# Will this change to a Trainium2 kernel pass its check?

The kernel runs 3 model parts in a row (pe, gru, lumina) on the 8 cores of one Trainium2 chip. It is written with Tile and Bass and kept as a source tree under src/, which a build step joins into one file. The check builds it, runs it in the instruction-level simulator with the race detector on, and compares the outputs with a reference. The source before the change passes.

## The change

~~~diff
--- a/src/common/consts.py
+++ b/src/common/consts.py
@@ -3,7 +3,7 @@
 from src.common.names import ALU, BF, F32, P
 ROWS = (
     ("k_mats", 0, (P, 4, P), BF, "start", "end"),
-    ("k_minus", 1024, (P, P), F32, "start", "end"),
+    ("k_minus", 1024, (P, P), BF, "start", "end"),
     ("k_neghalf", 3200, (P, 1), F32, "start", "end"),
     ("k_eps", 3232, (P, 4), F32, "start", "end"),
 )
@@ -19,7 +19,7 @@
 def load(k, batch):
     nc, sb = k.nc, k.sb
     packed = nc.inline_tensor(tables(), name="const_tables")
-    minus = nc.inline_tensor((-np.eye(P)).astype(np.float32), name="const_minus")
+    minus = nc.inline_tensor((-np.eye(P)).astype(ml_dtypes.bfloat16), name="const_minus")
     batch.load(nc.scalar, sb.k_mats[:, :, :].rearrange("p a b -> p (a b)"), packed[:, :])
     batch.load(nc.scalar, sb.k_minus[:, :], minus[:, :])
     nc.gpsimd.memset(sb.k_neghalf[:, :], -0.5)
--- a/src/common/rope.py
+++ b/src/common/rope.py
@@ -23,25 +23,19 @@
             cols = ps[:, 4 * i * P : (4 * i + angles.shape[1]) * P]
             self.copied = k.act.mark(nc.scalar.copy(out, cols.rearrange("p (t c b) -> p t c b", c=8, b=16)))
 class Turn:
-    cos = sin = done = turned = None
-def rotate(k, raw, raw_mark, n, cos, sin, bank, bank_free, t1, t2, before, outs, adder):
+    turned = sin = done = None
+def rotate(k, raw, raw_mark, n, cos, sin, bank, bank_free, t1, t2, outs):
     nc, sb, r = k.nc, k.sb, Turn()
-    r.adder = adder
     ps = sb.bank(bank)[:, 0:n]
-    for line in (k.pe, k.pool):
-        line.after(*raw_mark)
+    k.pe.after(*raw_mark)
     k.pe.after(*bank_free)
     r.turned = k.pe.mark(nc.tensor.matmul(ps, lhsT=sb.k_turn[:, :], rhs=raw, start=True, stop=True))
-    if before:
-        k.pool.after(before.adder, before.done)
-        k.dve.after(before.adder, before.done)
-    r.cos = k.pool.mark(nc.gpsimd.tensor_mul(t1, raw, cos))
+    k.dve.after(*raw_mark)
+    nc.vector.tensor_mul(t1, raw, cos)
     k.dve.after(k.pe, r.turned)
-    r.sin = k.dve.mark(nc.vector.tensor_mul(t2, ps, sin))
-    adder.after(k.pool, r.cos)
-    adder.after(k.dve, r.sin)
+    r.sin = k.dve.chain(nc.vector.tensor_mul(t2, ps, sin))
     for rows, dst in outs:
-        inst = adder.e.tensor_tensor(out=dst, in0=t1[rows], in1=t2[rows], op=ALU.add)
-        r.done = k.pool.chain(inst) if adder is k.pool else k.dve.mark(inst)
+        inst = nc.vector.tensor_tensor(out=dst, in0=t1[rows], in1=t2[rows], op=ALU.add)
+    r.done = k.dve.mark(inst)
     return r
 
--- a/src/lumina/mod.py
+++ b/src/lumina/mod.py
@@ -22,15 +22,16 @@
     for c in range(KC):
         inst = nc.tensor.matmul(sb.bank(BANK)[:, j : j + 1], lhsT=w[:, c, at * P : (at + 1) * P], rhs=sb.l_silu[:, c : c + 1], start=(c == 0), stop=(c == KC - 1))
     return inst
-def columns(k, silu, first, count):
-    for j in range(first, first + count):
+def columns(k, silu, blocks):
+    for j in blocks:
         inst = chunk(k, j, silu)
     return k.pe.mark(inst)
 def send(k, mark):
     nc, sb = k.nc, k.sb
     k.dve.after(k.pe, mark)
-    k.pool.after(k.dve, k.dve.mark(nc.vector.tensor_add(sb.l_modown[:, :], sb.bank(BANK)[:, 0:9], vectors.col(k, "lumina_b_mod", 0, 9))))
+    k.pool.after(k.dve, read := k.dve.mark(nc.vector.tensor_add(sb.l_modown[:, :], sb.bank(BANK)[:, 0:9], vectors.col(k, "lumina_b_mod", 0, 9))))
     k.x.gather("mod", sb.l_mod[:, :, :], sb.l_modown[:, :])
+    return read
 def gains(k):
     nc, sb = k.nc, k.sb
     k.x.arrived(k.dve, "mod")
--- a/src/lumina/plan.py
+++ b/src/lumina/plan.py
@@ -42,7 +42,7 @@
     ("l_PT", V0 + 35328, (P, 3, 2, 256), BF, "l_att", "l_att"),
     ("l_lnr", V0 + 38400, (P, 2, 256), F32, "l_att", "l_att"),
     ("l_rl", V0 + 40448, (P, 2, 256), F32, "l_att", "l_att"),
-    ("l_m2", V0 + 42496, (P, 6), F32, "l_att", "l_att"),
+    ("l_m2", V0 + 42496, (P, 6), BF, "l_att", "l_att"),
     ("l_mix", V0 + 42528, (P, 2, 256), BF, "l_att", "l_wo"),
     ("l_send", V0 + 43552, (P, 8, 12, 32), BF, "l_wo", "l_down"),
     ("l_x2", V0 + 18432, (P, 12, 32), F32, "l_wo", "l_down"),
--- a/src/lumina/project.py
+++ b/src/lumina/project.py
@@ -58,6 +58,6 @@
         if i == 1:
             v = values(k, 1, h)
         k.dve.after(k.act, tables)
-        turns[i] = rope.rotate(k, sb.l_qg[:, i], (k.dve, normed[i]), TOKENS, sb.l_cosT[:, :], sb.l_sinT[:, :], i, (k.dve, normed[i]), sb.l_t1[:, i], sb.l_t2[:, i], None, plan[i][1], k.dve)
+        turns[i] = rope.rotate(k, sb.l_qg[:, i], (k.dve, normed[i]), TOKENS, sb.l_cosT[:, :], sb.l_sinT[:, :], i, (k.dve, normed[i]), sb.l_t1[:, i], sb.l_t2[:, i], plan[i][1])
     return turns, v
 
--- a/src/pe/attention.py
+++ b/src/pe/attention.py
@@ -60,11 +60,7 @@
         k.x.scatter(f"mix{j}", sb.pe_mixall[:, :, own : own + each], sb.pe_mix[:, :, own : own + each])
 def run(k, p):
     s = State()
-    last = len(CHUNKS) - 1
-    for i in range(len(CHUNKS)):
-        for which in range(2):
-            k.pe.after(p.turns[i, which].adder, p.turns[i, which].done)
-    k.pe.after(k.dve, p.values[last])
+    k.pe.after(k.dve, p.values[len(CHUNKS) - 1])
     k.pe.after(k.pool, p.blank)
     tables.use(k, tables.ATTENTION)
     maxes = [call for job in JOBS for call in max_units(k, s, job)]
--- a/src/pe/first.py
+++ b/src/pe/first.py
@@ -3,7 +3,7 @@
 from src.pe.config import CHUNKS, TILES, columns
 LAST = {3: 0, 7: 1, 9: 2}
 ROTATE = {8: 0, 10: 1, 12: 2}
-ANGLES = {6: 0, 9: 1, 11: 2}
+ANGLES = {5: 0, 7: 1, 8: 2}
 IDLE = {1: 3, 2: 3, 3: 3, 7: 2, 9: 2}
 def blank(k):
     nc, sb = k.nc, k.sb
@@ -41,7 +41,7 @@
             angles.add(k, [(sb.pe_angn[:, a, c[0] : c[0] + c[1]], columns(out, c)) for a, out in enumerate((sb.pe_cosT, sb.pe_sinT))])
         i = ROTATE.get(t)
         if i is not None:
-            project.turn(k, p, i, CHUNKS[i], angles.copied, k.dve if i == 2 else k.pool)
+            project.turn(k, p, i, CHUNKS[i], angles.copied)
             project.values(k, p, i, CHUNKS[i], marks[i][2], bias)
         i = LAST.get(t - 1)
         if i is not None:
--- a/src/pe/layer.py
+++ b/src/pe/layer.py
@@ -29,8 +29,7 @@
     for key, out, in_ in (*load.output_weights(k), *load.up_weights(k), *load.down_weights(k)[:4]):
         k.stream.push(key, out, in_)
     projected = first.run(k, loads)
-    for which in range(2):
-        k.sp.after(projected.turns[2, which].adder, projected.turns[2, which].done)
+    k.sp.after(k.dve, projected.turns[2, 1].done)
     load.own_rows(k, loads.own)
     for key, out, in_ in load.down_weights(k)[4:]:
         k.stream.push(key, out, in_, [(k.dve, k.norms.rows[TILES - 1])])
@@ -47,13 +46,14 @@
     def idle(i):
         if i == 0:
             k.pe.after(k.dve, s.divided[2, 1])
-            k.mod = mod.columns(k, silu, 0, 9)
+            mod.columns(k, silu, (6, 7))
+            warm(k, 6, 4)
         else:
-            warm(k, 6, 8)
-            mod.send(k, k.mod)
+            k.mod = mod.columns(k, silu, (8, 0, 1, 2, 3, 4, 5))
+            warm(k, 6, 4)
     h2 = output.run(k, x_mark, s, idle)
     tables.use(k, tables.GELU)
-    act, x2_mark = mlp.up(k, h2)
+    act, x2_mark = mlp.up(k, h2, (mod.BANK, mod.send(k, k.mod)))
     tables.use(k, tables.GATES)
     for line in (k.act, k.dve):
         k.x.departed(line, k.x.sent)
--- a/src/pe/mlp.py
+++ b/src/pe/mlp.py
@@ -5,7 +5,7 @@
 HC = HIDDEN // P
 BANKS = (0, 1, 2, 3, 6, 7, 4, 5)
 BANKS_ROWS = (4, 7)
-def up(k, ready):
+def up(k, ready, busy):
     nc, sb = k.nc, k.sb
     act = {}
     for line, mark in ready:
@@ -15,6 +15,7 @@
         if j % 4 == 0:
             k.stream.wait(k.pe, f"w_up{j // 4}")
         k.pe.after(k.act, act.get(j - 8))
+        k.pe.after(k.dve, busy[1] if BANKS[j % 8] == busy[0] else None)
         for c in range(KC):
             inst = nc.tensor.matmul(ps, lhsT=sb.w_up[:, j // 4, c, (j % 4) * P : (j % 4 + 1) * P], rhs=sb.pe_h2[:, c], start=(c == 0), stop=(c == KC - 1))
         k.act.after(k.pe, k.pe.mark(inst))
--- a/src/pe/plan.py
+++ b/src/pe/plan.py
@@ -27,7 +27,7 @@
     ("pe_PT0", A0, (P, 10, 512), BF, "att", "att"),
     ("pe_PT1", A0 + 10240, (P, 10, 512), BF, "att", "att"),
     ("pe_m2", A0 + 20480, (P, 2, 4, 2), F32, "att", "att"),
-    ("pe_m1", A0 + 20608, (P, 2, 4), F32, "att", "att"),
+    ("pe_m1", A0 + 20608, (P, 2, 4), BF, "att", "att"),
     ("pe_ln", A0 + 20672, (P, 512), F32, "att", "att"),
     ("pe_rl", A0 + 22720, (P, 512), F32, "att", "att"),
     ("pe_mix", A0 + 24768, (P, 8, 160), BF, "att", "wo"),
--- a/src/pe/project.py
+++ b/src/pe/project.py
@@ -53,23 +53,21 @@
     for which, bank in enumerate((BANK_Q, BANK_K)):
         k.act.after(k.pe, marks[which])
         before = s.turns.get((i - 1, which))
-        if before:
-            k.act.after(k.pool, before.cos)
+        k.act.after(k.dve, before.sin if before else None)
         s.raw[i, which] = k.act.mark(
             k.nc.scalar.activation(out=k.sb.pe_qb[:, which, 0:n], in_=k.sb.bank(bank)[:, 0:n], func=ACT.Identity, bias=k.sb.v_cqk[:, which : which + 1], scale=1.0)
         )
-def turn(k, s, i, chunk, tables, adder):
+def turn(k, s, i, chunk, tables):
     sb = k.sb
     _, _, t0, n, _, _ = chunk
     cols = slice(t0, t0 + n)
-    k.pool.after(k.act, tables)
     k.dve.after(k.act, tables)
     for which, dst in enumerate((sb.pe_qa, sb.pe_ka)):
         outs = [(slice(0, 64), dst[0:64, 0, cols]), (slice(64, 128), dst[0:64, 1, cols])]
         before = s.turns.get((i - 1, which))
         s.turns[i, which] = rope.rotate(
             k, sb.pe_qb[:, which, 0:n], (k.act, s.raw[i, which]), n, sb.pe_cosT[:, cols], sb.pe_sinT[:, cols], BANKS_TURN[which],
-            (k.dve, before.sin if before else None), sb.pe_t1[:, which, 0:n], sb.pe_t2[:, which, 0:n], before, outs, adder,
+            (k.dve, before.sin if before else None), sb.pe_t1[:, which, 0:n], sb.pe_t2[:, which, 0:n], outs,
         )
 def values(k, s, i, chunk, mark, bias):
     nc, sb = k.nc, k.sb
~~~

## Review

Nothing has been printed yet beyond the diff, which changes tile types, rotation engines, the order of modulation columns and several waits. Which files and line counts does src/ hold, so that each changed function can be followed to its callers?

~~~text
$ wc -l src/*
    1 src/NAME
  206 src/build.py
   34 src/common/arena.py
   30 src/common/consts.py
   26 src/common/exchange.py
   29 src/common/lines.py
    7 src/common/names.py
   43 src/common/norm.py
   19 src/common/results.py
   46 src/common/rope.py
   13 src/common/sections.py
   49 src/common/softmax.py
   23 src/common/stream.py
    6 src/common/tables.py
   57 src/common/vectors.py
    4 src/common/warm.py
    5 src/gru/config.py
   30 src/gru/layer.py
   18 src/gru/load.py
   21 src/gru/output.py
   23 src/gru/plan.py
   27 src/gru/state.py
   98 src/gru/steps.py
   44 src/lumina/attention.py
   10 src/lumina/config.py
   64 src/lumina/enter.py
   31 src/lumina/layer.py
   22 src/lumina/load.py
   51 src/lumina/mlp.py
   38 src/lumina/mod.py
   45 src/lumina/output.py
   68 src/lumina/plan.py
   62 src/lumina/project.py
   19 src/lumina/reduce.py
   35 src/main.py
   88 src/pe/attention.py
   13 src/pe/config.py
   51 src/pe/first.py
   63 src/pe/layer.py
   32 src/pe/load.py
   60 src/pe/mlp.py
   42 src/pe/norm.py
   49 src/pe/output.py
   45 src/pe/plan.py
   84 src/pe/project.py
   34 src/schedule.py
 1865 total
~~~

The list shows each source file with its length, with rope.py at 46 lines and lines.py at 29. What do the mark, after and chain methods of the line objects in lines.py do, since the changed rotation depends on them?

~~~text
$ cat -n src/common/lines.py | sed -n '1,29p'
1	class Line:
2	    def __init__(self, tc, engine, name):
3	        self.e, self.name = engine, name
4	        self.sem = tc.alloc_semaphore(f"line_{name}")
5	        self.n = 0
6	        self.seen = {}
7	    def mark(self, inst):
8	        inst.then_inc(self.sem, 1)
9	        self.n += 1
10	        return self.n
11	    def chain(self, inst):
12	        value = self.mark(inst)
13	        self.after(self, value)
14	        return value
15	    def after(self, line, value):
16	        if value and self.seen.get(line.name, 0) < value:
17	            self.e.wait_ge(line.sem, value)
18	            self.seen[line.name] = value
19	class Batch:
20	    def __init__(self, tc, name):
21	        self.name, self.sem, self.n = name, tc.alloc_semaphore(f"batch_{name}"), 0
22	    def load(self, engine, out, in_):
23	        engine.dma_start(out=out, in_=in_).then_inc(self.sem, 16)
24	        self.n += 16
25	        return self
26	    def done(self, line):
27	        if line.seen.get(self.name, 0) < self.n:
28	            line.e.wait_ge(self.sem, self.n)
29	            line.seen[self.name] = self.n
~~~

The file list gave lengths alone. Which engine and wait order does the unchanged rotate in rope.py use, and how does the angles code there mark its copies?

~~~text
$ cat -n src/common/rope.py | sed -n '1,46p'
1	from src.common.names import ALU, P
2	class Tables:
3	    def __init__(self, wide, bank):
4	        self.wide, self.bank, self.turned, self.copied = wide, bank, 0, 0
5	    def add(self, k, jobs):
6	        nc, sb = k.nc, k.sb
7	        k.pool.after(k.pe, self.turned)
8	        for i, (angles, _) in enumerate(jobs):
9	            n = angles.shape[1]
10	            for h in range(2):
11	                src = angles.unsqueeze(3).broadcast_to([P, n, 32, 2])
12	                spread = k.pool.mark(nc.gpsimd.tensor_copy(self.wide[:, 4 * i : 4 * i + n, h], src))
13	        k.pe.after(k.pool, spread)
14	        k.pe.after(k.act, self.copied)
15	        ps = sb.bank_bf(self.bank)
16	        for i, (angles, _) in enumerate(jobs):
17	            for t in range(angles.shape[1]):
18	                src = self.wide[:, 4 * i + t].rearrange("p h i two -> p (h i two)")
19	                inst = nc.tensor.transpose(ps[:, (4 * i + t) * P : (4 * i + t + 1) * P], src, sb.k_ident[:, :])
20	        self.turned = k.pe.mark(inst)
21	        k.act.after(k.pe, self.turned)
22	        for i, (angles, out) in enumerate(jobs):
23	            cols = ps[:, 4 * i * P : (4 * i + angles.shape[1]) * P]
24	            self.copied = k.act.mark(nc.scalar.copy(out, cols.rearrange("p (t c b) -> p t c b", c=8, b=16)))
25	class Turn:
26	    cos = sin = done = turned = None
27	def rotate(k, raw, raw_mark, n, cos, sin, bank, bank_free, t1, t2, before, outs, adder):
28	    nc, sb, r = k.nc, k.sb, Turn()
29	    r.adder = adder
30	    ps = sb.bank(bank)[:, 0:n]
31	    for line in (k.pe, k.pool):
32	        line.after(*raw_mark)
33	    k.pe.after(*bank_free)
34	    r.turned = k.pe.mark(nc.tensor.matmul(ps, lhsT=sb.k_turn[:, :], rhs=raw, start=True, stop=True))
35	    if before:
36	        k.pool.after(before.adder, before.done)
37	        k.dve.after(before.adder, before.done)
38	    r.cos = k.pool.mark(nc.gpsimd.tensor_mul(t1, raw, cos))
39	    k.dve.after(k.pe, r.turned)
40	    r.sin = k.dve.mark(nc.vector.tensor_mul(t2, ps, sin))
41	    adder.after(k.pool, r.cos)
42	    adder.after(k.dve, r.sin)
43	    for rows, dst in outs:
44	        inst = adder.e.tensor_tensor(out=dst, in0=t1[rows], in1=t2[rows], op=ALU.add)
45	        r.done = k.pool.chain(inst) if adder is k.pool else k.dve.mark(inst)
46	    return r
~~~

Lines 7 to 17 of lines.py show mark adding one to the engine's own semaphore and after dropping waits already seen; rope.py lines 31 to 42 hold the old buffer waits. In first.py, what surrounds the moved angle steps?

~~~text
$ cat -n src/pe/first.py | sed -n '1,51p'
1	from src.common import rope, tables
2	from src.pe import norm, project
3	from src.pe.config import CHUNKS, TILES, columns
4	LAST = {3: 0, 7: 1, 9: 2}
5	ROTATE = {8: 0, 10: 1, 12: 2}
6	ANGLES = {6: 0, 9: 1, 11: 2}
7	IDLE = {1: 3, 2: 3, 3: 3, 7: 2, 9: 2}
8	def blank(k):
9	    nc, sb = k.nc, k.sb
10	    k.pool.chain(nc.gpsimd.memset(sb.pe_va[:, :, 64:192], 1.0))
11	    k.pool.chain(nc.gpsimd.memset(sb.pe_qa[64:128, :, :], 0.0))
12	    return k.pool.chain(nc.gpsimd.memset(sb.pe_ka[64:128, :, :], 1.0))
13	def run(k, loads):
14	    sb = k.sb
15	    n, p = norm.Norm(), project.Chunks()
16	    p.blank = blank(k)
17	    tables.use(k, tables.GATES)
18	    loads.consts.done(k.pe)
19	    angles = rope.Tables(sb.pe_angx, project.BANK_SPARE)
20	    norm.stats(k, n, 0, loads.x[0])
21	    norm.rows(k, n, 0)
22	    norm.stats(k, n, 1, loads.x[1])
23	    norm.rows(k, n, 1)
24	    norm.scale(k, n, 0)
25	    norm.turn(k, n, 0, (0, 1), project.BANK_SPARE, 10)
26	    marks = {}
27	    for t in range(2, TILES + 3):
28	        if t < TILES:
29	            norm.stats(k, n, t, loads.x[t])
30	            norm.rows(k, n, t)
31	        if t - 1 < TILES:
32	            norm.scale(k, n, t - 1)
33	            k.pe.after(k.act, angles.copied)
34	            norm.turn(k, n, t - 1, (0, 1), project.BANK_SPARE, IDLE.get(t - 1, 0))
35	        if t == 3:
36	            scaled, bias = project.fold(k, loads.qkv, loads.early)
37	        i = ANGLES.get(t)
38	        if i is not None:
39	            loads.angles.done(k.pool)
40	            c = CHUNKS[i]
41	            angles.add(k, [(sb.pe_angn[:, a, c[0] : c[0] + c[1]], columns(out, c)) for a, out in enumerate((sb.pe_cosT, sb.pe_sinT))])
42	        i = ROTATE.get(t)
43	        if i is not None:
44	            project.turn(k, p, i, CHUNKS[i], angles.copied, k.dve if i == 2 else k.pool)
45	            project.values(k, p, i, CHUNKS[i], marks[i][2], bias)
46	        i = LAST.get(t - 1)
47	        if i is not None:
48	            marks[i] = project.products(k, p, i, CHUNKS[i], [(k.act, n.copied[t - 1]), (k.dve, scaled)])
49	            project.raw(k, p, i, CHUNKS[i][3], marks[i])
50	    k.norms, p.last, p.angles = n, marks[2][2], angles.copied
51	    return p
~~~

The rotate lines showed that the sine product waits for the turn matmul on the vector engine. How do the staging, turn and values functions of project.py order the banks and raw buffers across chunks?

~~~text
$ cat -n src/pe/project.py | sed -n '1,80p'
1	from src.common import rope
2	from src.common.names import ACT, ALU, P
3	from src.pe.config import CHUNKS, KC
4	BANK_Q, BANK_K, BANKS_TURN, BANK_V, BANK_SPARE = 2, 3, (4, 5), 6, 7
5	def fold(k, weights, early):
6	    nc, sb = k.nc, k.sb
7	    weights.done(k.pe)
8	    early.done(k.pe)
9	    ps, pv = sb.bank(BANK_Q), sb.bank(BANK_K)[:, 0:P]
10	    for i in range(2):
11	        for c in range(KC):
12	            nc.tensor.matmul(ps[:, i : i + 1], lhsT=sb.w_qkv[:, i, c], rhs=sb.v_ba[:, c : c + 1], start=(c == 0), stop=False)
13	        inst = nc.tensor.matmul(ps[:, i : i + 1], lhsT=sb.v_bqkv[:, i], rhs=sb.k_ones[0:1, 0:1], start=False, stop=True)
14	    qk = k.pe.mark(inst)
15	    for c in range(KC):
16	        nc.tensor.matmul(pv, lhsT=sb.v_ba[:, c : c + 1].broadcast_to([P, P]), rhs=sb.w_qkv[:, 2, c], start=(c == 0), stop=False)
17	    v = k.pe.mark(nc.tensor.matmul(pv, lhsT=sb.k_ones[0:1, :], rhs=sb.v_bqkv[:, 2], start=False, stop=True))
18	    early.done(k.dve)
19	    gains = k.dve.mark(nc.vector.tensor_copy(sb.v_gaf[:, :], sb.v_ga[:, :]))
20	    k.dve.after(k.pe, qk)
21	    nc.vector.tensor_copy(sb.v_cqk[:, :], ps[:, 0:2])
22	    k.act.after(k.pe, v)
23	    bias = k.act.mark(nc.scalar.copy(sb.pe_cvb[:, :], pv))
24	    k.dve.after(k.pe, v)
25	    k.dve.after(k.dve, gains)
26	    for c in range(KC):
27	        inst = nc.vector.tensor_scalar_mul(sb.w_qkv[:, :, c], sb.w_qkv[:, :, c], sb.v_gaf[:, c : c + 1])
28	    return k.dve.mark(inst), bias
29	class Chunks:
30	    def __init__(self):
31	        self.raw, self.turns, self.values = {}, {}, {}
32	def products(k, s, i, chunk, ready):
33	    nc, sb = k.nc, k.sb
34	    _, _, t0, n, _, _ = chunk
35	    for line, mark in ready:
36	        k.pe.after(line, mark)
37	    marks = []
38	    for which, bank in enumerate((BANK_Q, BANK_K)):
39	        ps = sb.bank(bank)[:, 0:n]
40	        k.pe.after(k.act, s.raw.get((i - 1, which)))
41	        for c in range(KC):
42	            inst = nc.tensor.matmul(ps, lhsT=sb.w_qkv[:, which, c], rhs=sb.pe_hT[:, c, t0 : t0 + n], start=(c == 0), stop=(c == KC - 1))
43	        marks.append(k.pe.mark(inst))
44	    ps = sb.bank(BANK_V)[:, 0:n]
45	    k.pe.after(k.dve, s.values.get(i - 1))
46	    for t in range(n // P):
47	        for c in range(KC):
48	            at = t0 + t * P
49	            inst = nc.tensor.matmul(ps[:, t * P : (t + 1) * P], lhsT=sb.pe_hT[:, c, at : at + P], rhs=sb.w_qkv[:, 2, c], start=(c == 0), stop=(c == KC - 1))
50	    marks.append(k.pe.mark(inst))
51	    return marks
52	def raw(k, s, i, n, marks):
53	    for which, bank in enumerate((BANK_Q, BANK_K)):
54	        k.act.after(k.pe, marks[which])
55	        before = s.turns.get((i - 1, which))
56	        if before:
57	            k.act.after(k.pool, before.cos)
58	        s.raw[i, which] = k.act.mark(
59	            k.nc.scalar.activation(out=k.sb.pe_qb[:, which, 0:n], in_=k.sb.bank(bank)[:, 0:n], func=ACT.Identity, bias=k.sb.v_cqk[:, which : which + 1], scale=1.0)
60	        )
61	def turn(k, s, i, chunk, tables, adder):
62	    sb = k.sb
63	    _, _, t0, n, _, _ = chunk
64	    cols = slice(t0, t0 + n)
65	    k.pool.after(k.act, tables)
66	    k.dve.after(k.act, tables)
67	    for which, dst in enumerate((sb.pe_qa, sb.pe_ka)):
68	        outs = [(slice(0, 64), dst[0:64, 0, cols]), (slice(64, 128), dst[0:64, 1, cols])]
69	        before = s.turns.get((i - 1, which))
70	        s.turns[i, which] = rope.rotate(
71	            k, sb.pe_qb[:, which, 0:n], (k.act, s.raw[i, which]), n, sb.pe_cosT[:, cols], sb.pe_sinT[:, cols], BANKS_TURN[which],
72	            (k.dve, before.sin if before else None), sb.pe_t1[:, which, 0:n], sb.pe_t2[:, which, 0:n], before, outs, adder,
73	        )
74	def values(k, s, i, chunk, mark, bias):
75	    nc, sb = k.nc, k.sb
76	    _, _, t0, n, _, _ = chunk
77	    ps = sb.bank(BANK_V)[:, 0:n].rearrange("p (t f) -> p t f", f=P)
78	    a, tiles = t0 // P, n // P
79	    k.dve.after(k.pe, mark)
80	    k.dve.after(k.act, bias)
~~~

The earlier lines did not show the softmax code that k_minus and the m1 tiles feed. Which instructions in softmax.py read and write them, and do the operand and output types follow from the tiles?

~~~text
$ cat -n src/common/softmax.py | sed -n '1,49p'
1	from src.common.names import ACT, AXIS, P
2	class Pass:
3	    def __init__(self, banks):
4	        self.banks, self.count, self.written, self.read = banks, 0, {}, {}
5	    def take(self, k):
6	        u = self.count
7	        self.count += 1
8	        if u >= len(self.banks):
9	            k.pe.after(*self.read[u - len(self.banks)])
10	        return u, self.banks[u % len(self.banks)]
11	def max_unit(k, ring, q, keys, k0, n, out):
12	    nc = k.nc
13	    u, bank = ring.take(k)
14	    ps = k.sb.bank(bank, 2)
15	    for at in range(0, n, 512):
16	        m = min(512, n - at)
17	        inst = nc.tensor.matmul(ps[:, at : at + m], lhsT=q, rhs=keys[:, k0 + at : k0 + at + m], start=True, stop=True)
18	    ring.written[u] = k.pe.mark(inst)
19	    k.dve.after(k.pe, ring.written[u])
20	    ring.read[u] = (k.dve, k.dve.mark(nc.vector.reduce_max(out=out, in_=ps[:, 0:n], axis=AXIS.X)))
21	def max_rows(k, m, mark, count, ring, q_row):
22	    nc = k.nc
23	    u, bank = ring.take(k)
24	    ps = k.sb.bank(bank)[64:65, 0 : count * P]
25	    k.pe.after(k.dve, mark)
26	    for i in range(count):
27	        inst = nc.tensor.matmul(ps[:, i * P : (i + 1) * P], lhsT=m[:, i : i + 1], rhs=k.sb.k_minus[:, :], start=True, stop=True)
28	    ring.written[u] = k.pe.mark(inst)
29	    k.act.after(k.pe, ring.written[u])
30	    ring.read[u] = (k.act, k.act.mark(nc.scalar.copy(q_row, ps)))
31	    return ring.read[u][1]
32	def score_unit(k, ring, q, keys, n, scale, probs, probs_free):
33	    nc = k.nc
34	    u, bank = ring.take(k)
35	    ps = k.sb.bank(bank)[:, 0:n]
36	    ring.written[u] = k.pe.mark(nc.tensor.matmul(ps, lhsT=keys, rhs=q, start=True, stop=True))
37	    k.act.after(k.pe, ring.written[u])
38	    k.act.after(*probs_free)
39	    ring.read[u] = (k.act, k.act.mark(nc.scalar.activation(out=probs, in_=ps, func=ACT.Exp, scale=scale)))
40	    return ring.read[u][1]
41	def value_unit(k, out, values, probs, probs_mark, first, last):
42	    k.pe.after(k.act, probs_mark)
43	    return k.pe.mark(k.nc.tensor.matmul(out, lhsT=values, rhs=probs, start=first, stop=last))
44	def halves(odd):
45	    return (slice(64, 128), slice(0, 64)) if odd else (slice(0, 64), slice(64, 128))
46	def log(k, out, sums):
47	    return k.nc.scalar.activation(out=out, in_=sums, func=ACT.Ln)
48	def inverse(k, out, logs):
49	    return k.nc.scalar.activation(out=out, in_=logs, func=ACT.Exp, scale=-1.0)
~~~

The earlier lines did not show attention in full. In pe/attention.py, which waits does the matrix engine keep when the turn waits at the start of run go away, and how does it use the maxima?

~~~text
$ cat -n src/pe/attention.py | sed -n '1,80p'
1	from src.common import softmax, tables
2	from src.common.names import AXIS, P
3	from src.pe.config import CHUNKS, SCALE, TILES
4	PIECES = ((0, 640), (640, 640))
5	BANKS_MAX, BANKS_SCORE, BANKS_OUT = (0, 2), (4, 5), (6, 7)
6	JOBS = [(j, h) for j in range(len(CHUNKS)) for h in range(2)]
7	LEAD = 3
8	LATER = (1, 3)
9	class State:
10	    def __init__(self):
11	        self.max_ring, self.score_ring = softmax.Pass(BANKS_MAX), softmax.Pass(BANKS_SCORE)
12	        self.rows, self.scored, self.weighed, self.inverse, self.divided = {}, {}, {}, {}, {}
13	def max_units(k, s, job):
14	    sb, nc = k.sb, k.nc
15	    j, h = job
16	    _, _, t0, n, _, _ = CHUNKS[j]
17	    tiles = n // P
18	    def unit(t, i):
19	        k0, width = PIECES[i]
20	        softmax.max_unit(k, s.max_ring, sb.pe_qa[:, h, t0 + t * P : t0 + (t + 1) * P], sb.pe_ka[:, h], k0, width, sb.pe_m2[:, h, t, i : i + 1])
21	    def finish():
22	        m = sb.pe_m1[:, h, 0:tiles]
23	        k.dve.after(*s.max_ring.read[s.max_ring.count - 1])
24	        mark = k.dve.mark(nc.vector.reduce_max(out=m, in_=sb.pe_m2[:, h, 0:tiles], axis=AXIS.X))
25	        s.rows[job] = softmax.max_rows(k, m, mark, tiles, s.max_ring, sb.pe_qa[64:65, h, t0 : t0 + n])
26	    return [lambda t=t, i=i: unit(t, i) for t in range(tiles) for i in range(2)] + [finish]
27	def score(k, s, job, t):
28	    sb, (j, h) = k.sb, job
29	    _, _, t0, n, _, _ = CHUNKS[j]
30	    probs = (sb.pe_PT0, sb.pe_PT1)[h]
31	    if t == 0:
32	        k.pe.after(k.act, s.rows[job])
33	    free = (k.pe, s.weighed.get((j - 1, h, t)))
34	    s.scored[job, t] = softmax.score_unit(k, s.score_ring, sb.pe_qa[:, h, t0 : t0 + n], sb.pe_ka[:, h, t * P : (t + 1) * P], n, SCALE, probs[:, t, 0:n], free)
35	def value(k, s, job, t):
36	    sb, (j, h) = k.sb, job
37	    n = CHUNKS[j][3]
38	    probs = (sb.pe_PT0, sb.pe_PT1)[h]
39	    if t == 0:
40	        k.pe.after(k.dve, s.divided.get((j - 1, h)))
41	    s.weighed[j, h, t] = softmax.value_unit(k, sb.bank(BANKS_OUT[h])[:, 0:n], sb.pe_va[:, t, h * P : h * P + P], probs[:, t, 0:n], s.scored[job, t], t == 0, t == TILES - 1)
42	def invert(k, s, job):
43	    sb, (j, h) = k.sb, job
44	    n = CHUNKS[j][3]
45	    mine, sums = softmax.halves(h == 1)
46	    k.act.after(k.pe, s.weighed[j, h, TILES - 1])
47	    k.act.after(k.dve, s.divided.get((j - 1, h)))
48	    k.act.chain(softmax.log(k, sb.pe_ln[mine, 0:n], sb.bank(BANKS_OUT[h])[sums, 0:n]))
49	    s.inverse[job] = k.act.mark(softmax.inverse(k, sb.pe_rl[mine, 0:n], sb.pe_ln[mine, 0:n]))
50	def divide(k, s, job):
51	    sb, (j, h) = k.sb, job
52	    _, _, _, n, each, own = CHUNKS[j]
53	    mine = softmax.halves(h == 1)[0]
54	    src = sb.bank(BANKS_OUT[h])[mine, 0:n].rearrange("p (c w) -> p c w", w=each)
55	    rec = sb.pe_rl[mine, 0:n].rearrange("p (c w) -> p c w", w=each)
56	    k.dve.after(k.act, s.inverse[job])
57	    s.divided[job] = k.dve.mark(k.nc.vector.tensor_mul(sb.pe_mix[mine, :, own : own + each], src, rec))
58	    if h == 1:
59	        k.pool.after(k.dve, s.divided[job])
60	        k.x.scatter(f"mix{j}", sb.pe_mixall[:, :, own : own + each], sb.pe_mix[:, :, own : own + each])
61	def run(k, p):
62	    s = State()
63	    last = len(CHUNKS) - 1
64	    for i in range(len(CHUNKS)):
65	        for which in range(2):
66	            k.pe.after(p.turns[i, which].adder, p.turns[i, which].done)
67	    k.pe.after(k.dve, p.values[last])
68	    k.pe.after(k.pool, p.blank)
69	    tables.use(k, tables.ATTENTION)
70	    maxes = [call for job in JOBS for call in max_units(k, s, job)]
71	    units = [(job, t) for job in JOBS for t in range(TILES)]
72	    later = {}
73	    for _ in range(9 + LEAD):
74	        maxes.pop(0)()
75	    for i in range(len(units) + 2 + LATER[-1]):
76	        if i < len(units):
77	            score(k, s, *units[i])
78	        if maxes:
79	            maxes.pop(0)()
80	        if 2 <= i < len(units) + 2:
~~~

Line 27 of softmax.py shows the row maxima going through k_minus on the matrix engine, and the diff drops attention's turn waits while keeping its values wait. The first lines of mod.py were not shown in full by the diff. Which bank, weights and stream waits does chunk use for each block?

~~~text
$ cat -n src/lumina/mod.py | sed -n '1,38p'
1	from src.common import vectors
2	from src.common.names import ACT, P
3	from src.lumina.config import GAIN_A, GAIN_M, KC
4	BANK = 7
5	def vector(k, which, c=0, count=1):
6	    at = KC * which + c
7	    return k.sb.l_mod[:, :, :].rearrange("p r j -> p (r j)")[:, at : at + count]
8	def condition(k, cols):
9	    nc, sb = k.nc, k.sb
10	    cond = vectors.col(k, "lumina_cond", 0, KC)
11	    k.act.after(*cols)
12	    k.pool.after(*cols)
13	    k.pool.after(k.act, k.act.mark(nc.scalar.activation(out=sb.l_th[:, :], in_=cond, func=ACT.Tanh, scale=0.5)))
14	    k.pool.chain(nc.gpsimd.tensor_mul(sb.l_c0[:, :], sb.l_th[:, :], cond))
15	    k.pool.chain(nc.gpsimd.tensor_add(sb.l_c0[:, :], sb.l_c0[:, :], cond))
16	    return k.pool.mark(nc.gpsimd.tensor_scalar_mul(sb.l_silu[:, :], sb.l_c0[:, :], 0.5))
17	def chunk(k, j, silu):
18	    nc, sb = k.nc, k.sb
19	    w, key, at = (sb.l_w_mod0, "l_mod1", j) if j < 6 else (sb.l_w_mod1, "l_mod0", j - 6) if j < 8 else (sb.l_w_mod2, "l_mod2", 0)
20	    k.pe.after(k.pool, silu)
21	    k.stream.wait(k.pe, key)
22	    for c in range(KC):
23	        inst = nc.tensor.matmul(sb.bank(BANK)[:, j : j + 1], lhsT=w[:, c, at * P : (at + 1) * P], rhs=sb.l_silu[:, c : c + 1], start=(c == 0), stop=(c == KC - 1))
24	    return inst
25	def columns(k, silu, first, count):
26	    for j in range(first, first + count):
27	        inst = chunk(k, j, silu)
28	    return k.pe.mark(inst)
29	def send(k, mark):
30	    nc, sb = k.nc, k.sb
31	    k.dve.after(k.pe, mark)
32	    k.pool.after(k.dve, k.dve.mark(nc.vector.tensor_add(sb.l_modown[:, :], sb.bank(BANK)[:, 0:9], vectors.col(k, "lumina_b_mod", 0, 9))))
33	    k.x.gather("mod", sb.l_mod[:, :, :], sb.l_modown[:, :])
34	def gains(k):
35	    nc, sb = k.nc, k.sb
36	    k.x.arrived(k.dve, "mod")
37	    nc.vector.tensor_scalar_add(sb.l_g1[:, :], vector(k, GAIN_A, 0, KC), 1.0)
38	    return k.dve.mark(nc.vector.tensor_scalar_add(sb.l_g2[:, :], vector(k, GAIN_M, 0, KC), 1.0))
~~~

The earlier lines did not show the placement of tiles in full. In pe/plan.py, which tiles share bytes with the angle tables, the rotation buffers and the maxima, and for which sections?

~~~text
$ cat -n src/pe/plan.py | sed -n '1,45p'
1	from src.common.names import BF, F32, P
2	W_QKV, W_O, W_UP, W_DN, A0 = 4096, 10240, 26624, 92160, 157696
3	X_TILES = W_DN + 45056
4	DN_HEAD = 16
5	ROWS = (
6	    ("w_qkv", W_QKV, (P, 3, 8, P), BF, "start", "qkv"),
7	    ("w_o", W_O, (P, 8, 1024), BF, "start", "wo"),
8	    ("w_up", W_UP, (P, 8, 8, 512), BF, "start", "up"),
9	    ("w_dn", W_DN, (P, DN_HEAD, 1024), BF, "start", "down"),
10	    ("w_dn_tail", W_DN + DN_HEAD * 2048, (P, 32 - DN_HEAD, 1024), BF, "att", "down"),
11	    ("pe_x", X_TILES, (P, 10, 1024), BF, "start", "qkv"),
12	    ("pe_hT", A0, (P, 8, 1280), BF, "start", "qkv"),
13	    ("pe_hn", W_DN + 32768, (P, 4, 1024), BF, "start", "qkv"),
14	    ("pe_qb", A0 + 24576, (P, 2, 512), BF, "start", "qkv"),
15	    ("pe_t1", A0 + 26624, (P, 2, 512), BF, "start", "qkv"),
16	    ("pe_t2", W_DN + 40960, (P, 2, 512), BF, "start", "qkv"),
17	    ("pe_cvb", A0 + 28672, (P, P), F32, "start", "qkv"),
18	    ("pe_qa", A0 + 29184, (P, 2, 1280), BF, "start", "att"),
19	    ("pe_ka", A0 + 34304, (P, 2, 1280), BF, "start", "att"),
20	    ("pe_va", A0 + 39424, (P, 10, 256), BF, "start", "att"),
21	    ("pe_cosT", A0 + 44544, (P, 1280), BF, "start", "qkv"),
22	    ("pe_sinT", A0 + 47104, (P, 1280), BF, "start", "qkv"),
23	    ("pe_mixall", A0 + 49664, (P, 8, 160), BF, "start", "wo"),
24	    ("v_bqkv", A0 + 53504, (1, 3, P), BF, "start", "qkv"),
25	    ("pe_angn", A0 + 52224, (P, 2, 10, 32), BF, "start", "qkv"),
26	    ("pe_angx", W_DN + 43008, (P, 8, 2, 32, 2), BF, "start", "qkv"),
27	    ("pe_PT0", A0, (P, 10, 512), BF, "att", "att"),
28	    ("pe_PT1", A0 + 10240, (P, 10, 512), BF, "att", "att"),
29	    ("pe_m2", A0 + 20480, (P, 2, 4, 2), F32, "att", "att"),
30	    ("pe_m1", A0 + 20608, (P, 2, 4), F32, "att", "att"),
31	    ("pe_ln", A0 + 20672, (P, 512), F32, "att", "att"),
32	    ("pe_rl", A0 + 22720, (P, 512), F32, "att", "att"),
33	    ("pe_mix", A0 + 24768, (P, 8, 160), BF, "att", "wo"),
34	    ("pe_xo", A0 + 44544, (P, 2, 1024), BF, "att", "att"),
35	    ("pe_xT", A0 + 52224, (P, 8, 160), BF, "att", "wo"),
36	    ("pe_x2", A0, (P, 8, 160), F32, "wo", "down"),
37	    ("pe_x2b", A0 + 5120, (P, 8, 160), BF, "wo", "wo"),
38	    ("pe_c", A0 + 7680, (P, 8, 160), F32, "wo", "wo"),
39	    ("pe_sq", A0 + 12800, (P, 8, 160), BF, "wo", "wo"),
40	    ("pe_h2", A0 + 15360, (P, 8, 160), BF, "wo", "up"),
41	    ("pe_rstd", A0 + 17920, (P, 2, 160), F32, "wo", "wo"),
42	    ("pe_hid", A0 + 29184, (P, 32, 160), BF, "up", "down"),
43	    ("pe_y0", A0 + 19200, (P, 8, 160), BF, "down", "gru_out"),
44	    ("pe_y0n", A0 + 21760, (P, 2, 1024), BF, "down", "gru"),
45	)
~~~

Hazards open: rotation buffers, angle bank 7, modulation bank 7. In pe/norm.py, what shares bank 7 and the gpsimd engine with the earlier angle steps?

~~~text
$ cat -n src/pe/norm.py | sed -n '1,42p'
1	from src.common import consts
2	from src.common.warm import warm
3	from src.common.names import ALU, P
4	from src.pe.config import CHUNKS, EPS, KC
5	class Norm:
6	    def __init__(self):
7	        self.stats, self.roots, self.rows, self.turned, self.copied = {}, {}, {}, {}, {}
8	def stats(k, s, t, x_batch):
9	    nc, sb, slot = k.nc, k.sb, t % 3
10	    x = sb.pe_x[:, t]
11	    x_batch.done(k.dve)
12	    nc.vector.bn_stats(sb.v_st[:, slot, 0], x[:, 0:512])
13	    m = k.dve.mark(nc.vector.bn_stats(sb.v_st[:, slot, 1], x[:, 512:1024]))
14	    k.dve.after(k.dve, m)
15	    s.stats[t] = k.dve.mark(nc.vector.bn_aggr(sb.v_mv[:, slot], sb.v_st[:, slot].rearrange("p a b -> p (a b)")))
16	def rows(k, s, t):
17	    nc, sb, slot = k.nc, k.sb, t % 3
18	    rs = sb.v_rs[:, slot : slot + 1]
19	    k.pool.after(k.dve, s.stats[t])
20	    k.pool.chain(nc.gpsimd.tensor_scalar_add(rs, sb.v_mv[:, slot, 1:2], EPS))
21	    s.roots[t] = k.pool.mark(consts.inverse_root(k, rs, 1))
22	def scale(k, s, t):
23	    nc, sb, slot = k.nc, k.sb, t % 3
24	    k.dve.after(k.pool, s.roots[t])
25	    k.dve.after(k.dve, s.stats[t])
26	    k.dve.after(k.pe, s.turned.get(t - 4))
27	    s.rows[t] = k.dve.mark(
28	        nc.vector.tensor_scalar(out=sb.pe_hn[:, t % 4], in0=sb.pe_x[:, t], scalar1=sb.v_mv[:, slot, 0:1], scalar2=sb.v_rs[:, slot : slot + 1], op0=ALU.subtract, op1=ALU.mult)
29	    )
30	def turn(k, s, t, banks, spare, idle):
31	    nc, sb, bank = k.nc, k.sb, banks[t % 2]
32	    ps = sb.bank_bf(bank).rearrange("p (k t) -> p k t", k=KC)
33	    warm(k, spare, idle)
34	    k.pe.after(k.dve, s.rows[t])
35	    k.pe.after(k.act, s.copied.get(t - 2))
36	    for c in range(KC):
37	        inst = nc.tensor.transpose(ps[:, c], sb.pe_hn[:, t % 4, c:1024:KC], sb.k_ident[:, :])
38	    s.turned[t] = k.pe.mark(inst)
39	    first, blocks, at, n, _, _ = CHUNKS[min(t // 4, 2)]
40	    dst = sb.pe_hT[:, :, at : at + n].rearrange("p k (c i b) -> p k i c b", c=8, i=blocks)[:, :, t - first]
41	    k.act.after(k.pe, s.turned[t])
42	    s.copied[t] = k.act.mark(nc.scalar.copy(dst, ps.rearrange("p k (c b) -> p k c b", b=16)))
~~~

norm.py lines 12 to 14 let one wait cover two vector instructions, and scale waits for gpsimd roots; warm on bank 7 precedes the angle steps on the matrix engine. In pe/mlp.py, does the added wait stand before the first bank 7 matmul?

~~~text
$ cat -n src/pe/mlp.py | sed -n '1,60p'
1	from src.common import vectors
2	from src.common.names import ACT, ALU, P
3	from src.pe.config import HIDDEN, KC, OWN
4	from src.pe.plan import DN_HEAD
5	HC = HIDDEN // P
6	BANKS = (0, 1, 2, 3, 6, 7, 4, 5)
7	BANKS_ROWS = (4, 7)
8	def up(k, ready):
9	    nc, sb = k.nc, k.sb
10	    act = {}
11	    for line, mark in ready:
12	        k.pe.after(line, mark)
13	    for j in range(HC):
14	        ps = sb.bank(BANKS[j % 8])[:, 0:OWN]
15	        if j % 4 == 0:
16	            k.stream.wait(k.pe, f"w_up{j // 4}")
17	        k.pe.after(k.act, act.get(j - 8))
18	        for c in range(KC):
19	            inst = nc.tensor.matmul(ps, lhsT=sb.w_up[:, j // 4, c, (j % 4) * P : (j % 4 + 1) * P], rhs=sb.pe_h2[:, c], start=(c == 0), stop=(c == KC - 1))
20	        k.act.after(k.pe, k.pe.mark(inst))
21	        act[j] = k.act.mark(nc.scalar.activation(out=sb.pe_hid[:, j], in_=ps, func=ACT.Gelu_apprx_tanh, bias=vectors.col(k, "pe_b_up", j), scale=1.0))
22	        if j % 4 == 3:
23	            k.up_done[j // 4] = k.pe.n
24	    bias = sb.v_bdls[:, :].unsqueeze(2).broadcast_to([P, KC, OWN])
25	    k.dve.after(*ready[0])
26	    return act, k.dve.mark(nc.vector.tensor_tensor(out=sb.pe_x2[:, :, :], in0=sb.pe_x2[:, :, :], in1=bias, op=ALU.add))
27	def down(k, act, x2_mark, follow):
28	    nc, sb = k.nc, k.sb
29	    y = {}
30	    for m in range(KC):
31	        ps = sb.bank(BANKS[m % 4])[:, 0:OWN]
32	        k.pe.after(k.act, act[24 + m % 4])
33	        k.pe.after(k.dve, y.get(m - 4))
34	        for j in range(HC):
35	            if m == 0:
36	                k.pe.after(k.act, act[j])
37	                if j % 4 == 0:
38	                    k.stream.wait(k.pe, f"w_dn{j // 4}")
39	            w = sb.w_dn[:, j] if j < DN_HEAD else sb.w_dn_tail[:, j - DN_HEAD]
40	            inst = nc.tensor.matmul(ps, lhsT=w[:, m * P : (m + 1) * P], rhs=sb.pe_hid[:, j], start=(j == 0), stop=(j == HC - 1))
41	        k.dve.after(k.pe, k.pe.mark(inst))
42	        k.dve.after(k.dve, x2_mark)
43	        y[m] = k.dve.mark(
44	            nc.vector.scalar_tensor_tensor(out=sb.pe_y0[:, m], in0=ps, scalar=vectors.col(k, "pe_ls_m", m), in1=sb.pe_x2[:, m], op0=ALU.mult, op1=ALU.add)
45	        )
46	        follow(m, y[m])
47	    k.down_done = k.pe.n
48	    return y
49	def rows(k, y):
50	    nc, sb = k.nc, k.sb
51	    a, b = sb.bank_bf(BANKS_ROWS[0]), sb.bank_bf(BANKS_ROWS[1])[0:32]
52	    for m in range(KC):
53	        k.pe.after(k.dve, y[m])
54	        nc.tensor.transpose(a[:, m * P : (m + 1) * P], sb.pe_y0[:, m, 0:P], sb.k_ident[:, :])
55	        inst = nc.tensor.transpose(b[:, m * P : (m + 1) * P], sb.pe_y0[:, m, P:OWN], sb.k_ident[:, :])
56	    turned = k.pe.mark(inst)
57	    k.act.after(k.pe, turned)
58	    k.dve.after(k.pe, turned)
59	    wide = k.act.mark(nc.scalar.copy(sb.pe_y0n[:, 0], a))
60	    return wide, k.dve.mark(nc.vector.tensor_copy(sb.pe_y0n[0:32, 1], b))
~~~

pe/mlp.py shows index 5 of BANKS is bank 7, and the diff puts the wait ahead of its matmul. Does project.py's values function record a vector mark issued after the rotation sums?

~~~text
$ cat -n src/pe/project.py | sed -n '74,84p'
74	def values(k, s, i, chunk, mark, bias):
75	    nc, sb = k.nc, k.sb
76	    _, _, t0, n, _, _ = chunk
77	    ps = sb.bank(BANK_V)[:, 0:n].rearrange("p (t f) -> p t f", f=P)
78	    a, tiles = t0 // P, n // P
79	    k.dve.after(k.pe, mark)
80	    k.dve.after(k.act, bias)
81	    for h, at in ((0, 0), (1, 192)):
82	        add = sb.pe_cvb[:, 64 * h : 64 * h + 64].unsqueeze(1).broadcast_to([P, tiles, 64])
83	        inst = nc.vector.tensor_tensor(out=sb.pe_va[:, a : a + tiles, at : at + 64], in0=ps[:, :, 64 * h : 64 * h + 64], in1=add, op=ALU.add)
84	    s.values[i] = k.dve.mark(inst)
~~~

values ends with a vector mark issued after the sums (project.py line 84). Arena, vectors.py and the race detector's rules stayed unread. Does the changed kernel pass the check?

## Verdict

1. Rotation moves to the vector engine. Gpsimd cosine marks ordered t1 before; now the chained sine wait does, as one wait covers two bn_stats in pe/norm.py 12-14. The next rewrite of t1 follows a later chain.
2. pe_qb: the sine product follows both readers, so before.sin frees it. Attention keeps values[2], marked after the sums (first.py 44-45, project.py 84), and the blank wait.
3. Angles move to t = 5, 7, 8. The tables own their bytes from start, and bank 7 keeps its copied waits (first.py 33, rope.py 14).
4. Modulation: k.mod follows the last column. Bank 7 is reused at j = 5 of mlp.up, behind the new busy wait.
5. BF maxima: softmax.py 27 takes both operands as BF; the result already went into BF rows, so rounding likely stays equal.
6. The heaviest risk is the same-engine order of t1, whose detector rule was not read; likely accepted.

Forecast: passes.

## The check

~~~text
tile_stack_pe_gru_lumina.py: 44 modules, 1694 lines
Relative error of output 0 in the simulator: 2.944e-03
Relative error of output 1 in the simulator: 3.911e-03
Relative error of output 2 in the simulator: 4.379e-03
1 passed
~~~

## What the pass rests on

The run printed 1 passed with three output errors. The safety of bank 7 likely rests on the busy wait in mlp.up. Where do lib/concourse files describe RaceCondition, and is it judged by order or by simulated time?

~~~text
$ grep -rnE 'RaceCondition|race_detect|happens.before|vector.clock' lib/concourse
(library or docs, not printed)
~~~

The place and rule of the race detector were the question of the grep in lib/concourse. In the changed mlp.py, what is the exact text and indentation of the added busy wait, and does it occur once?

~~~text
$ cat -n src/pe/mlp.py | sed -n '8,28p'
8	def up(k, ready, busy):
9	    nc, sb = k.nc, k.sb
10	    act = {}
11	    for line, mark in ready:
12	        k.pe.after(line, mark)
13	    for j in range(HC):
14	        ps = sb.bank(BANKS[j % 8])[:, 0:OWN]
15	        if j % 4 == 0:
16	            k.stream.wait(k.pe, f"w_up{j // 4}")
17	        k.pe.after(k.act, act.get(j - 8))
18	        k.pe.after(k.dve, busy[1] if BANKS[j % 8] == busy[0] else None)
19	        for c in range(KC):
20	            inst = nc.tensor.matmul(ps, lhsT=sb.w_up[:, j // 4, c, (j % 4) * P : (j % 4 + 1) * P], rhs=sb.pe_h2[:, c], start=(c == 0), stop=(c == KC - 1))
21	        k.act.after(k.pe, k.pe.mark(inst))
22	        act[j] = k.act.mark(nc.scalar.activation(out=sb.pe_hid[:, j], in_=ps, func=ACT.Gelu_apprx_tanh, bias=vectors.col(k, "pe_b_up", j), scale=1.0))
23	        if j % 4 == 3:
24	            k.up_done[j // 4] = k.pe.n
25	    bias = sb.v_bdls[:, :].unsqueeze(2).broadcast_to([P, KC, OWN])
26	    k.dve.after(*ready[0])
27	    return act, k.dve.mark(nc.vector.tensor_tensor(out=sb.pe_x2[:, :, :], in0=sb.pe_x2[:, :, :], in1=bias, op=ALU.add))
28	def down(k, act, x2_mark, follow):
~~~

Line 18 of mlp.py holds the busy wait, once in the file, and the grep pointed to lib/concourse/race_detector.pyi, where lines 42 and 44 list error names. How does that stub describe the ordering rule for two accesses and for PSUM banks?

~~~text
$ cat -n lib/concourse/race_detector.pyi | sed -n '1,80p'
(library or docs, not printed)
~~~

race_detector.pyi lines 44 to 50 class as a race the accesses of two engines to one PSUM bank in the same 32-partition quadrant when no order stands between them, reads too and whether or not their bytes overlap. Does the kernel fail once line 18 of src/pe/mlp.py, the busy wait on bank 7, is gone?

The busy wait in src/pe/mlp.py line 18 holds the matrix engine at j = 5 until the vector add in mod.send has read bank 7. That add now stands after the norm, so the ready marks of feature_norm precede it, and act.get(-3) gives no mark at j = 5. Without the wait nothing read orders the vector read of bank 7 before the matmul that overwrites it, and the race detector should report a bank conflict or a race, a data race in either case.

~~~diff
--- a/src/pe/mlp.py
+++ b/src/pe/mlp.py
@@ -15,7 +15,6 @@
         if j % 4 == 0:
             k.stream.wait(k.pe, f"w_up{j // 4}")
         k.pe.after(k.act, act.get(j - 8))
-        k.pe.after(k.dve, busy[1] if BANKS[j % 8] == busy[0] else None)
         for c in range(KC):
             inst = nc.tensor.matmul(ps, lhsT=sb.w_up[:, j // 4, c, (j % 4) * P : (j % 4 + 1) * P], rhs=sb.pe_h2[:, c], start=(c == 0), stop=(c == KC - 1))
         k.act.after(k.pe, k.pe.mark(inst))
~~~

Data race: the race detector reports PSUM bank 7, with the vector tensor_add of mod.send and the matmul of mlp.up at j = 5 unordered; no deadlock and no refusal by the build.

~~~text
tile_stack_pe_gru_lumina.py: 44 modules, 1693 lines
E   concourse.bass_interp.WorkerRaceCondition: Worker process crashed during simulation: 1 (exit code 1), 2 (exit code 1), 3 (exit code 1), 4 (exit code 1), 5 (exit code 1), 6 (exit code 1), 7 (exit code 1), 8 (exit code 1)
E   Worker 1 raised bass_rust.PsumBankConflict: PSUM bank conflict (core 0): PE WRITE(psum_banks) and the earlier DVE READ(psum_banks) both use PSUM bank 7, partitions 0-31, and nothing orders them: the earlier instruction is DVE instruction #150 and engine PE is only synchronized with DVE instructions through #149. Two engines may not access one 2048-byte PSUM bank within the same 32-partition quadrant at the same time, reads included and whether or not their bytes overlap (here partitions 0-127 on DVE and 0-127 on PE): the bank is one single-ported RAM per partition and the hardware does not arbitrate. On trn2 the NEFF runs to completion and NRT reports TRAINIUM_NC_ERROR_TYPE_PSUM_COLLISION (NRT_EXEC_COMPLETED_WITH_ERR, code 1004), a colliding read can return corrupted data and a colliding Activation or DVE write is mostly dropped; measured for every pairing of a PE write, an Activation read or write and a DVE read or write in one block, clean across quadrants and across banks. Order the two with a semaphore wait, or put them on different banks. (neuron-cc's scheduler fences such p
E   Prior Instruction I-1791 : DVE TensorTensor wait:S[line_pe]>=211 out=[dt.float32@timed_kernel/l_modown_181_set:[[9, 128], [1, 9]]] in=[dt.float32@psum_banks_set+3584:[[4096, 128], [1, 9]], dt.float32@timed_kernel/v_cols_106_set+80:[[128, 128], [1, 9]]] op=AluOpType.add  update:S[line_dve]++1 layer=timed_kernel
E   Current Instruction I-1847 :  PE Matmult out=[dt.float32@psum_banks_set+3584:[[4096, 128], [1, 160]]] in=[dt.bfloat16@timed_kernel/pe_h2_150_set:[[1280, 128], [1, 160]], dt.bfloat16@timed_kernel/w_up_118_set+4224:[[32768, 128], [1, 128]]] start_tensor_calc=True stop_tensor_calc=False tile_size=(128, 128) tile_position=(0, 0)  layer=timed_kernel
E   Prior READ AP: PhysicalAccessPattern(ap=[[4096, 128], [1, 9]], offset=3584, dtype=dt.float32, dynamic_ap_info=None, memref='psum_banks', memsetref='psum_banks_set', shape_register=None, bass_ap=None)
E   Current WRITE AP: PhysicalAccessPattern(ap=[[4096, 128], [1, 160]], offset=3584, dtype=dt.float32, dynamic_ap_info=None, memref='psum_banks', memsetref='psum_banks_set', shape_register=None, bass_ap=None)
E   Prior Instruction Traceback:
E     File "test_sim_stack_pe_gru_lumina.py", line 1161, in test_tile_stack_pe_gru_lumina
E       _rtest()
E     File "test_sim_stack_pe_gru_lumina.py", line 867, in test_tile_stack_pe_gru_lumina
E       _ret = tile_stack_pe_gru_lumina_kernel(tc, ins, outs)
E     File "src/main.py:35, in tile_stack_pe_gru_lumina_kernel
E       schedule__run(k)
E     File "src/schedule.py:12, in schedule__run
E       y, entry = pe_layer__run(k)
E     File "src/pe/layer.py:56, in pe_layer__run
E       act, x2_mark = pe_mlp__up(k, h2, (lumina_mod__BANK, lumina_mod__send(k, k.mod)))
E     File "src/lumina/mod.py:32, in lumina_mod__send
E       k.pool.after(k.dve, read := k.dve.mark(nc.vector.tensor_add(sb.l_modown[:, :], sb.bank(lumina_mod__BANK)[:, 0:9], common_vectors__col(k, "lumina_b_mod", 0, 9))))
E   Current Instruction Traceback:
E     File "test_sim_stack_pe_gru_lumina.py", line 1161, in test_tile_stack_pe_gru_lumina
E       _rtest()
E     File "test_sim_stack_pe_gru_lumina.py", line 867, in test_tile_stack_pe_gru_lumina
E       _ret = tile_stack_pe_gru_lumina_kernel(tc, ins, outs)
E     File "src/main.py:35, in tile_stack_pe_gru_lumina_kernel
E       schedule__run(k)
E     File "src/schedule.py:12, in schedule__run
E       y, entry = pe_layer__run(k)
E     File "src/pe/layer.py:56, in pe_layer__run
E       act, x2_mark = pe_mlp__up(k, h2, (lumina_mod__BANK, lumina_mod__send(k, k.mod)))
E     File "src/pe/mlp.py:19, in pe_mlp__up
E       inst = nc.tensor.matmul(ps, lhsT=sb.w_up[:, j // 4, c, (j % 4) * common_names__P : (j % 4 + 1) * common_names__P], rhs=sb.pe_h2[:, c], start=(c == 0), stop=(c == pe_config__KC - 1))
E   (The other workers' errors are in this exception's `raised`, and on stderr.)
1 failed
~~~

## Why

The change moves mod.send out of idle and behind output.run in src/pe/layer.py, so its vector tensor_add, which reads PSUM bank 7, is issued after output.run has returned the marks h2 that mlp.up awaits. The added busy wait in src/pe/mlp.py takes the mark of that read and stands before the matmul at j = 5, which writes bank 7. With the wait the check passed; with that line alone removed, the run raised PsumBankConflict: the read was DVE instruction #150, and PE was synchronized through #149. The runs do not isolate the rotation, angle, column-order or BF changes. In these versions, the bank 7 overwrite in mlp.up held where a matrix-engine wait reached a vector mark at or after the modulation read, and failed where the waits reached just the vector instruction before it.

Read before the verdict: src/common/lines.py:1-29, src/common/rope.py:1-46, src/pe/first.py:1-51, src/pe/project.py:1-80, src/common/softmax.py:1-49, src/pe/attention.py:1-80, src/lumina/mod.py:1-38, src/pe/plan.py:1-45, src/pe/norm.py:1-42, src/pe/mlp.py:1-60, src/pe/project.py:74-84.
